# Will this change to a Trainium2 kernel pass its check?

The kernel runs 3 model parts in a row (jina, sd15, granite350) on the 8 cores of one Trainium2 chip. It is written with Tile and Bass and kept as a source tree under src/, which a build step joins into one file. The check builds it, runs it in the instruction-level simulator with the race detector on, and compares the outputs with a reference. The source before the change passes.

## The change

~~~diff
--- a/src/common/consts.py
+++ b/src/common/consts.py
@@ -1,6 +1,6 @@
 from types import SimpleNamespace
 import numpy as np
-from concourse import bass, mybir
+from concourse import mybir
 from src.common.arena import F32
 from src.common.section import Section
 ALU = mybir.AluOpType
@@ -8,40 +8,29 @@
     r = arena.consts
     c = SimpleNamespace()
     c.eye, c.ones = r.place("eye", [128, 128]), r.place("ones", [128, 128])
-    c.ramp = r.place("ramp", [128, 128], F32)
-    c.shift = r.place("shift", [128, 2], F32)
-    c.shift_row, c.own_row = r.place("shift_row", [1, 2], F32), r.place("own_row", [1, 5])
+    c.slope_row = r.place("slope_row", [1, 3])
     c.eps = {e: r.place(f"eps{e}", [128, 1], F32) for e in (1e-05, 1e-06)}
-    c.raw = [r.place(f"vec_raw{i}", [128, 128]) for i in range(2)]
-    c.vec = [r.place(f"vec{i}", [128, 128], F32) for i in range(2)]
+    c.raw = [r.place(f"vec_raw{i}", [128, 128]) for i in range(3)]
+    c.vec = [r.place(f"vec{i}", [128, n], F32) for i, n in enumerate((8, 128, 128))]
     return c
-def load_own(k):
-    c = k.const
-    shift = k.nc.inline_tensor(np.array([[0.0, 1.0], [-1.0, 0.0]], np.float32), name="parity_table")
-    k.stream.load("load_own", [
-        (c.shift_row, c.shift_row[:], shift[bass.ds(k.parity, 1), :]), (c.own_row, c.own_row[:, 0:3], k.ins["jina_slope"][:].unsqueeze(0)),
-    ])
-def spread_own(k, bank):
+def spread_slopes(k, bank):
     c, slope = k.const, k.jina.slope
-    with Section(k, "own", c.shift_row, c.own_row, c.ones, c.shift, slope, bank) as s:
-        d = s.dve(k.dve.tensor_copy(out=c.own_row[:, 3:5], in_=c.shift_row[:]))
-        k.pe.wait_ge(s.DVE, d)
-        n = s.pe(k.pe.matmul(bank[:, 0:5], lhsT=c.ones[0:1, :], rhs=c.own_row[:], start=True, stop=True))
+    with Section(k, "slopes", c.slope_row, c.ones, slope, bank) as s:
+        n = s.pe(k.pe.matmul(bank[:, 0:3], lhsT=c.ones[0:1, :], rhs=c.slope_row[:], start=True, stop=True))
         k.dve.wait_ge(s.PE, n)
         s.dve(k.dve.tensor_scalar(out=slope[:], in0=bank[:, 0:3], scalar1=-1.0, scalar2=None, op0=ALU.mult))
-        s.dve(k.dve.tensor_copy(out=c.shift[:], in_=bank[:, 3:5]))
 def make(k):
-    c = k.const
+    c, ramp = k.const, k.granite.shift
     with Section(k, "consts", *c.eps.values()) as s:
         d = s.dve(k.dve.memset(c.ones[:], 1.0))
         s.out(s.DVE, d, c.ones)
-        n = s.pool(k.pool.iota(c.ramp[:], [[1, 128]], base=0, channel_multiplier=-1, allow_small_or_imprecise_dtypes=True))
+        n = s.pool(k.pool.iota(ramp[:], [[1, 128]], base=0, channel_multiplier=-1, allow_small_or_imprecise_dtypes=True))
         for t in c.raw:
             d = s.dve(k.dve.memset(t[:], 0.0))
             s.out(s.DVE, d, t)
         k.dve.wait_ge(s.POOL, n)
-        d = s.dve(k.dve.tensor_scalar(out=c.eye[:], in0=c.ramp[:], scalar1=0.0, scalar2=None, op0=ALU.is_equal))
-        s.out(s.DVE, d, c.eye, c.ramp)
+        d = s.dve(k.dve.tensor_scalar(out=c.eye[:], in0=ramp[:], scalar1=0.0, scalar2=None, op0=ALU.is_equal))
+        s.out(s.DVE, d, c.eye, ramp)
         for e, t in c.eps.items():
             s.dve(k.dve.memset(t[:], e))
 
--- a/src/common/vectors.py
+++ b/src/common/vectors.py
@@ -1,9 +1,9 @@
 from src.common import mm
 from src.common.section import Section
 REPEATED = ("granite350_cos", "granite350_sin")
-def table(early, late):
+def table(*tiles):
     rows = {}
-    for tile, layer in enumerate((early, late)):
+    for tile, layer in enumerate(tiles):
         at = 0
         for name, widths in layer:
             rows[name] = (tile, at, widths)
@@ -27,9 +27,10 @@
 def make(k, tile, bank):
     c = k.const
     with Section(k, "vectors", c.raw[tile], c.eye, c.vec[tile], bank) as s:
-        n = s.pe(mm.turn(k, bank[:, 0:128], c.raw[tile][:], c.eye[:]))
+        cols = c.vec[tile].shape[1]
+        n = s.pe(mm.turn(k, bank[:, 0:cols], c.raw[tile][:], c.eye[:, 0:cols]))
         k.act.wait_ge(s.PE, n)
-        s.act(k.act.copy(out=c.vec[tile][:], in_=bank[:, 0:128]))
+        s.act(k.act.copy(out=c.vec[tile][:], in_=bank[:, 0:cols]))
 def tile_of(k, name):
     return k.const.vec[k.vec_rows[name][0]]
 def column(k, name, i=0, rows=128):
--- a/src/granite/keys.py
+++ b/src/granite/keys.py
@@ -30,7 +30,7 @@
 def rotation(k):
     t, c = k.granite, k.const
     cos, sin = (vectors.column(k, f"granite350_{x}") for x in ("cos", "sin"))
-    with Section(k, "g_rotation", t.rot, t.shift, t.q2, c.eye, c.vec[1]) as s:
+    with Section(k, "g_rotation", t.rot, t.shift, t.q2, c.eye, c.vec[2]) as s:
         d = s.dve(k.dve.tensor_scalar(out=t.shift[:], in0=t.shift[:], scalar1=sin, scalar2=None, op0=ALU.mult))
         k.dve.wait_ge(s.DVE, d)
         s.dve(k.dve.scalar_tensor_tensor(out=t.rot[:], in0=c.eye[:], scalar=cos, in1=t.shift[:], op0=ALU.mult, op1=ALU.add))
--- a/src/jina/attend.py
+++ b/src/jina/attend.py
@@ -4,17 +4,17 @@
 from src.common.section import Section
 ACT, ALU = mybir.ActivationFunctionType, mybir.AluOpType
 def gaps(k):
-    t, shift = k.jina, k.const.shift
-    with Section(k, "j_gaps", t.gap, shift) as s:
-        n = s.pool(k.pool.iota(t.gap[:], [[0, 2], [2, 640]], base=-512, channel_multiplier=-2, allow_small_or_imprecise_dtypes=True))
+    t = k.jina
+    with Section(k, "j_gaps", t.gap) as s:
+        n = s.pool(k.pool.iota(t.gap[:], [[1, 3], [2, 640]], base=-513, channel_multiplier=-2, allow_small_or_imprecise_dtypes=True))
         k.act.wait_ge(s.POOL, n)
-        for i in range(2):
-            s.act(k.act.activation(out=t.gap[:, i, :], in_=t.gap[:, i, :], func=ACT.Abs, bias=shift[:, i : i + 1]))
+        s.act(k.act.activation(out=t.gap[:], in_=t.gap[:], func=ACT.Abs))
 def biases(k):
     t = k.jina
+    gap = t.gap[:, bass.ds(1 - k.pool_parity, 2), :]
     with Section(k, "j_bias", t.gap, t.slope, *t.bias) as s:
         for c in range(3):
-            s.dve(k.dve.tensor_scalar(out=t.bias[c][:], in0=t.gap[:], scalar1=t.slope[:, c : c + 1], scalar2=None, op0=ALU.mult))
+            s.pool(k.pool.tensor_scalar(out=t.bias[c][:], in0=gap, scalar1=t.slope[:, c : c + 1], scalar2=None, op0=ALU.mult))
 def window(slot):
     return slice(256 - 128 * slot, 640 - 128 * slot)
 def units(p, first):
@@ -24,12 +24,11 @@
     ]
 def scores(k, u, bank):
     t = k.jina
-    rows = slice(64, 128) if u.c == 1 else slice(0, 64)
-    q, key = (t.q_c, t.k_c) if u.c == 2 else (t.q_ab, t.k_ab)
+    q, key = t.q[u.c], t.kq_c if u.c == 2 else t.k_ab
     cols = bass.ds(k.pe_parity * 384 + 128 * u.slot, 128) if u.c == 2 else slice(128 * u.slot, 128 * u.slot + 128)
     with Section(k, "j_scores", q, key, bank) as s:
         for lo, hi in ((0, 512), (512, 768)):
-            last = k.pe.matmul(bank[:, lo:hi], lhsT=q[rows, cols], rhs=key[rows, lo:hi], start=True, stop=True)
+            last = k.pe.matmul(bank[:, lo:hi], lhsT=q[:, cols], rhs=key[:, lo:hi], start=True, stop=True)
         s.pe(last)
 def weigh(k, u, bank):
     t, b = k.jina, u.b
@@ -62,18 +61,18 @@
         s.out(s.PE, n, t.p[b], diag)
 def mix(k, u):
     t, p, pt, half = k.jina, u.p, k.jina.pt[u.d], u.p.part.half
-    bank = k.ps.b6 if u.c == 2 else k.ps.b7
-    rows = slice(64, 128) if u.c == 1 else slice(0, 64)
-    out = bank[0:64, 384:512] if u.c == 2 else bank[rows, 0:128]
+    bank, at, first = ((k.ps.b7, 0, 0), (k.ps.b7, 128, 0), (k.ps.b6, 0, 128))[u.c]
     with Section(k, "j_mix", t.v, bank, *([k.const.vec[0], p.mix] if u.c else [])) as s:
-        n = s.pe(mm.acc(k, out, ((t.v[:, j, 64 * u.c : 64 * u.c + 64], pt[:, 128 * j : 128 * j + 128]) for j in range(6))))
+        v = lambda j: t.v[:, 192 * j + first : 192 * j + first + 128]
+        n = s.pe(mm.acc(k, bank[:, at : at + 128], ((v(j), pt[:, 128 * j : 128 * j + 128]) for j in range(6))))
         s.out(s.PE, n, pt)
         if u.c == 0:
             return
         blocks = 128 // half
         dst = p.mix[:, blocks * u.i : blocks * (u.i + 1), :]
-        split = lambda ap: ap.rearrange("p (s i) -> p s i", i=half)
         k.act.wait_ge(s.PE, n)
-        part, src, rows = (dst[:, :, 0:half], bank[:, 0:128], 128) if u.c == 1 else (dst[0:64, :, half : 2 * half], out, 64)
-        s.act(k.act.activation(out=part, in_=split(src), func=ACT.Identity, bias=vectors.column(k, "jina_b_v", u.c - 1, rows)))
+        low, high = slice(0, 64), slice(64, 128)
+        for rows, col, to, chunk in ((low, 0, 0, 0), (high, 128, 0, 0)) if u.c == 1 else ((low, 0, half, 1),):
+            src = bank[rows, col : col + 128].rearrange("p (s i) -> p s i", i=half)
+            s.act(k.act.activation(out=dst[rows, :, to : to + half], in_=src, func=ACT.Identity, bias=vectors.column(k, "jina_b_v", chunk)[rows]))
 
--- a/src/jina/config.py
+++ b/src/jina/config.py
@@ -9,8 +9,8 @@
     **{f"jina_b_{x}": (ALL,) for x in ("gate", "up")},
     "jina_w_down": (ALL, None),
 }
+HEAD_VECTORS = [(f"jina_b_{x}", (128, 64)) for x in "qkv"]
 VECTORS = [
-    *((f"jina_b_{x}", (128, 64)) for x in "qkv"),
     *((f"jina_{x}", (128,) * 6) for x in ("b_o", "g_a", "b_a", "b_down", "g_m", "b_m")),
     *((f"jina_b_{x}", (128,) * 3) for x in ("gate", "up")),
 ]
--- a/src/jina/load.py
+++ b/src/jina/load.py
@@ -6,6 +6,7 @@
 def keys(k):
     t, (_, _, wk), (_, _, wq) = k.jina, _weight(k, k.jina.wk, "k"), _weight(k, k.jina.wq, "q")
     k.stream.load("j_load_wk", [
+        (k.const.slope_row, k.const.slope_row[:], k.ins["jina_slope"][:].unsqueeze(0)),
         (t.wk, t.wk[:], wk[:, :, 0:128]), (t.wc, t.wc[:, :, 0:64], wk[:, :, 128:192]), (t.wc, t.wc[:, :, 64:128], wq[:, :, 128:192]),
     ], "act")
 def positions(k):
@@ -14,7 +15,7 @@
     k.stream.load("j_load_x", [(t.x[i], t.x[i][:], x[i // 3, i % 3]) for i in range(6)])
 def others(k):
     t, (_, _, wq) = k.jina, _weight(k, k.jina.wq, "q")
-    k.stream.load("j_load_wqv", [(t.wq, t.wq[:], wq[:, :, 0:128]), _weight(k, t.wv, "v")])
+    k.stream.load("j_load_wqv", [_weight(k, t.wv, "v"), (t.wq, t.wq[:], wq[:, :, 0:128])], "act")
 def own(k):
     t, ins = k.jina, k.ins
     loads, at = [], 0
--- a/src/jina/mixer.py
+++ b/src/jina/mixer.py
@@ -7,14 +7,20 @@
 def banks(k, p):
     return (k.ps.P1, k.ps.b6) if p.part.first == 0 else (k.ps.P0, k.ps.b5)
 def own_rows(k):
-    t, bank, eye = k.jina, k.ps.P1, k.const.eye
-    with Section(k, "j_own", t.xo, t.xo_t, bank, eye, k.const.vec[0]) as s:
-        for m in range(TILES):
-            last = mm.turn(k, bank[:, 128 * m : 128 * m + 96], t.xo[:, 128 * m : 128 * m + 128], eye[0:96, 0:96])
-        n = s.pe(last)
-        k.dve.wait_ge(s.PE, n)
-        view = bank[:, 0:768].rearrange("p (m r) -> p m r", m=TILES)[:, :, 0:96]
-        s.dve(k.dve.tensor_tensor(out=t.xo_t[:], in0=view, in1=vectors.columns(k, "jina_b_o", TILES, 96), op=ALU.add))
+    t, bank, eye = k.jina, k.ps.b6, k.const.eye
+    with Section(k, "j_own", t.xo, t.xo_t, bank, eye, k.const.vec[1]) as s:
+        for half in range(2):
+            if half:
+                k.pe.wait_ge(s.DVE, d)
+            for m in range(3):
+                at = 128 * (3 * half + m)
+                last = mm.turn(k, bank[:, 96 * m : 96 * m + 96], t.xo[:, at : at + 128], eye[0:96, 0:96])
+            n = s.pe(last)
+            k.dve.wait_ge(s.PE, n)
+            tiles = slice(3 * half, 3 * half + 3)
+            d = s.dve(k.dve.tensor_tensor(
+                out=t.xo_t[:, tiles], in0=bank[:, 0:288].rearrange("p (m r) -> p m r", m=3), in1=vectors.columns(k, "jina_b_o", TILES, 96)[:, tiles], op=ALU.add
+            ))
 def _added(k, s, p, n, base):
     rows = p.part.rows
     view = banks(k, p)[0][:, 0 : TILES * rows].rearrange("p (m r) -> p m r", m=TILES)
@@ -40,7 +46,7 @@
         gain=f"jina_g_{x}", bias=f"jina_b_{x}", eps=EPS, outs=outs,
     )
 def add_bias(k, p):
-    with Section(k, "j_bias_down", p.x1, k.const.vec[0]) as s:
+    with Section(k, "j_bias_down", p.x1, k.const.vec[1]) as s:
         s.dve(k.dve.tensor_tensor(out=p.x1[:], in0=p.x1[:], in1=vectors.columns(k, "jina_b_down", TILES, p.part.rows), op=ALU.add))
 def total(k, p):
     wide, _ = banks(k, p)
--- a/src/jina/plan.py
+++ b/src/jina/plan.py
@@ -12,6 +12,7 @@
     for p in (t.crit, t.rest):
         _rows(p, r)
         _feed(p, r)
+    t.gap = arena.region("jina_rows", t.crit.scratch).place("j_gap", [128, 3, 640], F32)
     t.xo = r.place("j_xo", [96, D])
     t.xo_t = r.place("j_xo_t", [128, TILES, 96], F32)
     t.y_s = r.place("s_y", [32, 640])
@@ -21,18 +22,13 @@
     t.x_t = r.place("j_x_t", [128, TILES, D])
     t.wk, t.wq, t.wc = (r.place(f"j_w{x}", [128, TILES, 128]) for x in "kqc")
     t.wv = r.place("j_wv", [128, TILES, 192])
-    at = r.used
-    t.gap = r.place("j_gap", [128, 2, 640], F32)
-    after, r.used = r.used, at
-    third = r.place("j_s2", [128, D], F32), r.place("j_p2", [128, D])
-    r.used = after
     t.slope = r.place("j_slope", [128, 3], F32)
     t.bias = [r.place(f"j_bias{c}", [128, 2, 640], F32) for c in range(3)]
-    t.k_ab, t.k_c = r.place("j_k_ab", [128, D]), r.place("j_k_c", [64, D])
-    t.q_ab, t.q_c = r.place("j_q_ab", [128, 384]), r.place("j_q_c", [64, D])
-    t.v = r.place("j_v", [128, 6, 192])
-    t.s = [*(r.place(f"j_s{i}", [128, D], F32) for i in range(2)), third[0]]
-    t.p = [*(r.place(f"j_p{i}", [128, D]) for i in range(2)), third[1]]
+    t.k_ab, t.kq_c = r.place("j_k_ab", [128, D]), r.place("j_kq_c", [128, D])
+    t.q = [r.place("j_q_a", [128, 384]), r.place("j_q_b", [128, 384]), r.place("j_q_c", [128, D])]
+    t.v = r.place("j_v", [128, 6 * 192 + 64])
+    t.s = [r.place(f"j_s{i}", [128, D], F32) for i in range(3)]
+    t.p = [r.place(f"j_p{i}", [128, D]) for i in range(3)]
     t.pt = [r.place(f"j_pt{i}", [128, D]) for i in range(2)]
     t.diag = [r.place(f"j_diag{i}", [128, 128]) for i in range(2)]
     t.low, t.sum, t.inv = ([r.place(f"j_{x}{i}", [128, 1], F32) for i in range(3)] for x in ("low", "sum", "inv"))
--- a/src/jina/qkv.py
+++ b/src/jina/qkv.py
@@ -2,62 +2,65 @@
 from src.common import mm, vectors
 from src.common.section import Section
 ACT, ALU = mybir.ActivationFunctionType, mybir.AluOpType
-def turn(k):
-    t = k.jina
-    with Section(k, "j_turn_x", *t.x, t.x_t, k.const.eye, k.ps.P0, k.ps.P1) as s:
-        _turn(k, s)
-def keys(k):
-    t = k.jina
-    with Section(k, "j_keys", t.x_t, t.wk, k.ps.P0) as s:
-        s.pe(_features(k, k.ps.P0, t.wk))
 def project(k):
+    t, ps, c = k.jina, k.ps, k.const
+    used = (*t.x, t.x_t, t.wk, t.wq, t.wc, t.wv, t.k_ab, t.kq_c, *t.q, t.v, c.eye, c.vec[0], ps.P0, ps.P1, ps.b4, ps.b5, ps.b6, ps.b7)
+    with Section(k, "j_qkv", *used) as s:
+        left = _turn(k, s, 0, None)
+        for i in range(6):
+            turned = left
+            if i < 5:
+                left = _turn(k, s, i + 1, turned)
+            else:
+                k.pe.wait_ge(s.ACT, turned[0])
+                k.pe.wait_ge(s.DVE, turned[1])
+            n = _block(k, s, i)
+            if i == 1 or i == 3:
+                k.act.wait_ge(s.PE, n)
+                s.act(k.act.copy(out=t.v[:, 192 * (i - 1) : 192 * (i + 1)], in_=(ps.b6 if i == 1 else ps.b7)[:, 0:384]))
+            if i == 3:
+                _leave(k, s, n, 0, 512)
+        mine = bass.ds(k.pe_parity * 384, 384)
+        q = s.pe(mm.acc(k, ps.b4[:, 0:384], ((t.wq[:, f, :], t.x_t[:, f, mine]) for f in range(6))))
+        _leave(k, s, n, 512, 768)
+        third = s.total[s.ACT]
+        s.act(k.act.copy(out=t.v[:, 960:1152], in_=ps.P1[:, 768:960]))
+        bias = lambda i, rows: vectors.column(k, "jina_b_q", i)[rows]
+        k.dve.wait_ge(s.PE, q)
+        for h, rows in enumerate((slice(0, 64), slice(64, 128))):
+            s.dve(k.dve.tensor_scalar(out=t.q[h][rows, :], in0=ps.b4[rows, 0:384], scalar1=bias(0, rows), scalar2=0.125, op0=ALU.add, op1=ALU.mult))
+        s.dve(k.dve.tensor_copy(out=t.v[:, 768:960], in_=ps.P0[:, 768:960]))
+        k.dve.wait_ge(s.ACT, third + 1)
+        s.dve(k.dve.tensor_scalar(out=t.q[2][0:64, :], in0=ps.P1[64:128, 0:768], scalar1=bias(1, slice(0, 64)), scalar2=0.125, op0=ALU.add, op1=ALU.mult))
+def _turn(k, s, i, left):
     t, ps = k.jina, k.ps
-    used = (t.x_t, t.wq, t.wc, t.k_ab, t.k_c, t.q_ab, t.q_c, k.const.vec[0], ps.P0, ps.P1, ps.b4)
-    with Section(k, "j_qkv", *used) as s:
-        _project(k, s)
-def _turn(k, s):
-    t, free = k.jina, []
-    for i in range(6):
-        bank = (k.ps.P0, k.ps.P1)[i % 2]
-        if i >= 2:
-            k.pe.wait_ge(*free[i - 2])
-        for f in range(6):
-            last = mm.turn(k, bank[:, 128 * f : 128 * f + 128], t.x[i][:, 128 * f : 128 * f + 128], k.const.eye[:])
+    if left:
+        k.pe.wait_ge(s.ACT, left[0])
+        k.pe.wait_ge(s.DVE, left[1])
+    at = slice(128 * i, 128 * i + 128)
+    for bank, first, count in ((ps.b4, 0, 4), (ps.b5, 4, 2)):
+        for f in range(count):
+            last = mm.turn(k, bank[:, 128 * f : 128 * f + 128], t.x[i][:, 128 * (first + f) : 128 * (first + f) + 128], k.const.eye[:])
         n = s.pe(last)
-        dst, src = t.x_t[:, :, 128 * i : 128 * i + 128], bank[:, 0:768].rearrange("p (f r) -> p f r", f=6)
-        if i % 2:
+        src = bank[:, 0 : 128 * count].rearrange("p (f r) -> p f r", f=count)
+        if first == 0:
             k.act.wait_ge(s.PE, n)
-            free.append((s.ACT, s.act(k.act.copy(out=dst, in_=src))))
+            a = s.act(k.act.copy(out=t.x_t[:, 0:4, at], in_=src))
         else:
             k.dve.wait_ge(s.PE, n)
-            free.append((s.DVE, s.dve(k.dve.tensor_copy(out=dst, in_=src))))
-def _features(k, ps, w):
-    t = k.jina
-    for a, b in ((0, 512), (512, 768)):
-        last = mm.acc(k, ps[:, a:b], ((w[:, f, :], t.x_t[:, f, a:b]) for f in range(6)))
-    return last
-def _project(k, s):
+            d = s.dve(k.dve.tensor_copy(out=t.x_t[:, 4:6, at], in_=src))
+    return a, d
+def _block(k, s, i):
     t, ps = k.jina, k.ps
-    col = lambda name, i, rows: vectors.column(k, name, i, rows)
-    s.dve(k.dve.tensor_scalar(out=t.k_ab[:], in0=ps.P0[:, 0:768], scalar1=col("jina_b_k", 0, 128), scalar2=None, op0=ALU.add))
-    mine = bass.ds(k.pe_parity * 384, 384)
-    n = s.pe(mm.acc(k, ps.b4[:, 0:384], ((t.wq[:, f, :], t.x_t[:, f, mine]) for f in range(6))))
+    at = slice(128 * i, 128 * i + 128)
+    for bank, w in ((ps.P0, t.wk), (ps.P1, t.wc)):
+        mm.acc(k, bank[:, at], ((w[:, f, :], t.x_t[:, f, at]) for f in range(6)))
+    bank, first = ((ps.b6, 0), (ps.b6, 192), (ps.b7, 0), (ps.b7, 192), (ps.P0, 768), (ps.P1, 768))[i]
+    return s.pe(mm.acc(k, bank[:, first : first + 192], ((t.x_t[:, f, at], t.wv[:, f, :]) for f in range(6))))
+def _leave(k, s, n, lo, hi):
+    t, ps = k.jina, k.ps
     k.dve.wait_ge(s.PE, n)
-    s.dve(k.dve.tensor_scalar(out=t.q_ab[:], in0=ps.b4[:, 0:384], scalar1=col("jina_b_q", 0, 128), scalar2=0.125, op0=ALU.add, op1=ALU.mult))
-    n = s.pe(_features(k, ps.P1, t.wc))
+    s.dve(k.dve.tensor_scalar(out=t.k_ab[:, lo:hi], in0=ps.P0[:, lo:hi], scalar1=vectors.column(k, "jina_b_k", 0), scalar2=None, op0=ALU.add))
     k.act.wait_ge(s.PE, n)
-    s.act(k.act.activation(out=t.k_c[:], in_=ps.P1[0:64, 0:768], func=ACT.Identity, bias=col("jina_b_k", 1, 64)))
-    k.dve.wait_ge(s.PE, n)
-    s.dve(k.dve.tensor_scalar(out=t.q_c[:], in0=ps.P1[64:128, 0:768], scalar1=col("jina_b_q", 1, 64), scalar2=0.125, op0=ALU.add, op1=ALU.mult))
-def values(k):
-    t, ps = k.jina, k.ps
-    banks = (ps.b6, ps.b7, ps.b5)
-    with Section(k, "j_values", t.x_t, t.wv, t.v, *banks) as s:
-        for i, bank in enumerate(banks):
-            for j in range(2):
-                block = slice(128 * (2 * i + j), 128 * (2 * i + j) + 128)
-                last = mm.acc(k, bank[:, 192 * j : 192 * j + 192], ((t.x_t[:, f, block], t.wv[:, f, :]) for f in range(6)))
-            n = s.pe(last)
-            k.act.wait_ge(s.PE, n)
-            s.act(k.act.copy(out=t.v[:, 2 * i : 2 * i + 2, :].rearrange("p a c -> p (a c)"), in_=bank[:, 0:384]))
+    s.act(k.act.activation(out=t.kq_c[:, lo:hi], in_=ps.P1[:, lo:hi], func=ACT.Identity, bias=vectors.column(k, "jina_b_k", 1)))
 
--- a/src/schedule.py
+++ b/src/schedule.py
@@ -28,7 +28,7 @@
     k.jina = j_plan.place(k.arena)
     k.sd15 = s_plan.place(k.arena, k.jina)
     k.granite = g_plan.place(k.arena, k.jina)
-    k.vec_rows = vectors.table(jina.VECTORS, sd15.VECTORS + granite.VECTORS)
+    k.vec_rows = vectors.table(jina.HEAD_VECTORS, jina.VECTORS, sd15.VECTORS + granite.VECTORS)
     with tc.manual_schedule():
         _begin(k)
         _jina(k)
@@ -41,36 +41,31 @@
 def _begin(k):
     name = lambda layer: [n for n, _ in layer]
     t, ps = k.jina, k.ps
+    k.pe_parity, k.pool_parity = (e.snap(e.partition_id() & 1) for e in (k.pe, k.pool))
     j_load.keys(k)
+    j_load.positions(k)
+    vectors.load(k, name(jina.HEAD_VECTORS), "act")
+    j_load.others(k)
     consts.make(k)
-    k.dve.memset(k.sd15.wcq[:, :, 640:688], 0.0)
-    k.dve.memset(t.wo_c[64:128], 0.0)
+    for view in (t.q[0][64:128], t.q[1][0:64], t.q[2][64:128], t.v[:, 1152:1216], t.wo_c[64:128], k.sd15.wcq[:, :, 640:688]):
+        k.dve.memset(view, 0.0)
     for p in (t.crit, t.rest):
         k.dve.memset(p.mix[:], 0.0)
-    k.pe_parity = k.pe.snap(k.pe.partition_id() & 1)
-    j_load.positions(k)
+    j_attend.gaps(k)
+    ffn.table(k, ffn.LOGS)
+    vectors.load(k, name(jina.VECTORS), "sp")
     k.pid = k.sp.partition_id()
-    k.parity = k.sp.snap(k.pid & 1)
-    consts.load_own(k)
-    j_load.others(k)
-    vectors.load(k, name(jina.VECTORS)[:3], "act")
-    ffn.table(k, ffn.LOGS)
-    warm(k, ps.b7, 4)
-    vectors.load(k, name(jina.VECTORS)[3:], "sp")
-    j_qkv.turn(k)
-    j_qkv.keys(k)
-    consts.spread_own(k, ps.b6)
-    j_attend.gaps(k)
-    vectors.make(k, 0, ps.b7)
     j_load.own(k)
     s_load.memory(k)
     s_load.own(k, None)
     vectors.load(k, name(sd15.VECTORS + granite.VECTORS), "sp")
     g_keys.shift_table(k)
     s_load.cross(k, None)
+    consts.spread_slopes(k, ps.b6)
+    vectors.make(k, 0, ps.b7)
+    j_attend.biases(k)
     j_qkv.project(k)
-    j_attend.biases(k)
-    j_mixer.own_rows(k)
+    vectors.make(k, 1, ps.b7)
 def _keys(k):
     next(k.keys)
 def _drip(k, n):
@@ -86,8 +81,8 @@
             j_attend.scores(k, u[n + 1], pair[(n + 1) % 2])
         if n < 9:
             j_attend.weigh(k, u[n], pair[n % 2])
-        if n == 0:
-            j_qkv.values(k)
+        if n == 1:
+            j_mixer.own_rows(k)
         if n == 7:
             g_load.past_keys(k, 0, token.drop(k))
         if 1 <= n < 10:
@@ -117,7 +112,7 @@
     exchange.scatter(k, crit.sums[:], crit.all[:])
     s_memory.make(k)
     exchange.gather(k, k.sd15.cross[:], k.sd15.pack[:], "side")
-    vectors.make(k, 1, ps.b4)
+    vectors.make(k, 2, ps.b4)
     j_mixer.total(k, crit)
     g_load.queries(k, 0, token.drop(k))
     _norm(k, j_mixer.job(k, crit, "m"), lambda: warm(k, ps.P1, 3, 512))
--- a/src/sd15/cross.py
+++ b/src/sd15/cross.py
@@ -21,7 +21,7 @@
     )
 def add_bias(k, name):
     t = k.sd15
-    with Section(k, "s_bias", t.x, k.const.vec[1]) as s:
+    with Section(k, "s_bias", t.x, k.const.vec[2]) as s:
         s.dve(k.dve.tensor_tensor(out=t.x[:], in0=t.x[:], in1=vectors.columns(k, name, TILES, ROWS), op=ALU.add))
 def total(k):
     t, bank = k.sd15, k.ps.P1
--- a/src/sd15/own.py
+++ b/src/sd15/own.py
@@ -13,7 +13,7 @@
     )
 def residual(k, y0):
     t = k.sd15
-    with Section(k, "s_residual", y0, t.x, k.const.vec[1]) as s:
+    with Section(k, "s_residual", y0, t.x, k.const.vec[2]) as s:
         s.dve(k.dve.tensor_tensor(out=t.x[:], in0=y0[:, 0:TILES, :], in1=vectors.columns(k, "sd15_b_o", TILES, ROWS), op=ALU.add))
 def _every(k):
     return k.sd15.all[:, :, 0 : TILES * ROWS].rearrange("p r (m i) -> p m r i", m=TILES)
~~~

## Review

The diff splits the vector table into three tiles and narrows c.vec[0] to 8 columns, with make() turning only those columns. The vectors.py hunk shows neither the load nor the column helpers. This read asks how load writes c.raw[tile], which tile and queue it picks, and how column and columns index c.vec.

~~~text
$ cat -n src/common/vectors.py | sed -n '1,60p'
1	from src.common import mm
2	from src.common.section import Section
3	REPEATED = ("granite350_cos", "granite350_sin")
4	def table(early, late):
5	    rows = {}
6	    for tile, layer in enumerate((early, late)):
7	        at = 0
8	        for name, widths in layer:
9	            rows[name] = (tile, at, widths)
10	            at += len(widths)
11	        assert at <= 128, at
12	    return rows
13	def load(k, names, queue):
14	    loads = []
15	    for name in names:
16	        tile, at, widths = k.vec_rows[name]
17	        raw, src, done = k.const.raw[tile], k.ins[name], 0
18	        if name in REPEATED:
19	            loads.append((raw, raw[at : at + 1, :].rearrange("a (i w) -> a i w", w=32), src[:, :].unsqueeze(1).to_broadcast([1, 4, 32])))
20	        elif len(set(widths)) == 1:
21	            loads.append((raw, raw[at : at + len(widths), 0 : widths[0]], src[:].rearrange("(a w) -> a w", w=widths[0])))
22	        else:
23	            for i, w in enumerate(widths):
24	                loads.append((raw, raw[at + i : at + i + 1, 0:w], src[done : done + w].unsqueeze(0)))
25	                done += w
26	    k.stream.load("load_vectors", loads, queue)
27	def make(k, tile, bank):
28	    c = k.const
29	    with Section(k, "vectors", c.raw[tile], c.eye, c.vec[tile], bank) as s:
30	        n = s.pe(mm.turn(k, bank[:, 0:128], c.raw[tile][:], c.eye[:]))
31	        k.act.wait_ge(s.PE, n)
32	        s.act(k.act.copy(out=c.vec[tile][:], in_=bank[:, 0:128]))
33	def tile_of(k, name):
34	    return k.const.vec[k.vec_rows[name][0]]
35	def column(k, name, i=0, rows=128):
36	    tile, at, _ = k.vec_rows[name]
37	    return k.const.vec[tile][0:rows, at + i : at + i + 1]
38	def columns(k, name, count, n):
39	    tile, at, _ = k.vec_rows[name]
40	    return k.const.vec[tile][:, at : at + count].unsqueeze(2).to_broadcast([128, count, n])
~~~

Those lines show that load fills c.raw[tile] through k.stream.load, and column reads vec at the row offset, so six head rows fit 8 columns. In the diff's _begin, the head load now precedes consts.make, which memsets every c.raw tile to zero. This grep asks where Section, the stream's load, s.out and mm.turn are defined.

~~~text
$ grep -rnE 'class |def (load|out|turn|acc|place|region|__enter__|__exit__|snap)\b' src
src/common/mm.py:1:def acc(k, out, pairs):
src/common/mm.py:6:def turn(k, out, src, eye):
src/common/section.py:1:class Section:
src/common/section.py:6:    def __enter__(self):
src/common/section.py:9:    def __exit__(self, kind, *rest):
src/common/section.py:14:    def out(self, sem, count, *tensors):
src/common/ctx.py:3:class Ctx:
src/common/arena.py:25:class Region:
src/common/arena.py:28:    def place(self, name, shape, dtype=BF16):
src/common/arena.py:36:class Arena:
src/common/arena.py:47:    def region(self, name, skip=0):
src/common/rows_out.py:4:def turn(k, y_t, y, tiles, rows, bank):
src/common/stream.py:5:class Stream:
src/common/stream.py:10:    def load(self, name, loads, queue="sp", after=None):
src/common/consts.py:7:def place(arena):
src/common/vectors.py:13:def load(k, names, queue):
src/jina/config.py:17:class Part:
src/jina/plan.py:4:def place(arena):
src/jina/attend.py:52:def turn(k, u):
src/jina/qkv.py:5:def turn(k):
src/sd15/plan.py:4:def place(arena, jina):
src/build.py:43:class Module:
src/build.py:112:            self.edit(n.lineno, line.index(n.name.encode(), line.index(b"class " if isinstance(n, ast.ClassDef) else b"def ", n.col_offset) + 4), n.name, self.prefix + n.name)
src/build.py:158:def load(name):
src/build.py:181:    def place(name):
src/granite/plan.py:4:def place(arena, jina):
~~~

The grep placed Section in src/common/section.py and Stream.load in src/common/stream.py. This read of section.py asks what leaving a Section releases on the named tiles, and what s.out does for a tile such as c.raw[0].

~~~text
$ cat -n src/common/section.py | sed -n '1,60p'
1	class Section:
2	    def __init__(self, k, name, *used):
3	        self.used, self.ended, self.done, self.total = used, [], {}, {}
4	        self.PE, self.ACT, self.DVE, self.POOL = k.sems
5	        self._body = k.tc.tile_critical(name=name, done=self.done)
6	    def __enter__(self):
7	        self._body.__enter__()
8	        return self
9	    def __exit__(self, kind, *rest):
10	        if kind is None:
11	            for sem, n in self.total.items():
12	                self.done.setdefault((sem, n), []).extend(t[:] for t in self.used)
13	        return self._body.__exit__(kind, *rest)
14	    def out(self, sem, count, *tensors):
15	        self.done.setdefault((sem, count), []).extend(t[:] for t in tensors)
16	    def _count(self, sem, inst):
17	        inst.then_inc(sem, 1)
18	        self.total[sem] = self.total.get(sem, 0) + 1
19	        return self.total[sem]
20	    def pe(self, inst):
21	        return self._count(self.PE, inst)
22	    def act(self, inst):
23	        return self._count(self.ACT, inst)
24	    def dve(self, inst):
25	        return self._count(self.DVE, inst)
26	    def pool(self, inst):
27	        return self._count(self.POOL, inst)
~~~

The grep also placed Stream.load in src/common/stream.py at line 10, the call behind both the head-vector load and the weight loads. This read asks which semaphore each load raises, and how the written tile is released to readers.

~~~text
$ cat -n src/common/stream.py | sed -n '1,60p'
1	def blocks(tensor, dst, src, width=256):
2	    n = dst.shape[-1]
3	    cut = lambda ap, a: ap[:, a : min(n, a + width)] if len(ap.shape) == 2 else ap[:, :, a : min(n, a + width)]
4	    return [(tensor, cut(dst, a), cut(src, a)) for a in range(0, n, width)]
5	class Stream:
6	    def __init__(self, k):
7	        self.k = k
8	        self.rings = {"sp": [k.tc.alloc_semaphore(f"load_sp{i}") for i in range(10)], "act": [k.tc.alloc_semaphore(f"load_act{i}") for i in range(6)]}
9	        self.turn = {"sp": 0, "act": 0}
10	    def load(self, name, loads, queue="sp", after=None):
11	        ring, done, total, own = self.rings[queue], {}, {}, {}
12	        engine = {"sp": self.k.sp, "act": self.k.act}[queue]
13	        if after is not None:
14	            engine.keepalive_nop([engine.lower_ap(after[:])])
15	        with self.k.tc.tile_critical(name=name, done=done):
16	            for tensor, dst, src in loads:
17	                if tensor.name not in own:
18	                    own[tensor.name] = ring[self.turn[queue] % len(ring)], tensor
19	                    self.turn[queue] += 1
20	                    sem = own[tensor.name][0]
21	                    if sem in total:
22	                        engine.wait_ge(sem, total[sem])
23	                sem = own[tensor.name][0]
24	                engine.dma_start(out=dst, in_=src).then_inc(sem, 16)
25	                total[sem] = total.get(sem, 0) + 16
26	            last = {}
27	            for sem, tensor in own.values():
28	                last.setdefault(sem, []).append(tensor)
29	            for sem, tensors in last.items():
30	                done[(sem, total[sem])] = [t[:] for t in tensors]
~~~

Section passes used tiles and done counts to tc.tile_critical; Stream does likewise for c.raw[0]'s loads. Neither shows who waits when the memset follows the load. Open hazards: c.raw[0] load overwritten or raced, arena overflow, j_gap sharing crit rows, ramp in granite.shift, P0 and P1 columns. This grep asks where lib defines tile_critical.

~~~text
$ grep -rnE 'def tile_critical|def manual_schedule|critical.*done|def _critical|done:' lib/concourse
(library or docs, not printed)
~~~

The Section and Stream lines answered who raises semaphores but not the placement of tiles. The diff places j_gap in region jina_rows from t.crit.scratch on and adds a third raw and vec tile, so this read asks how Region.place and Arena.region compute offsets, limits and skips, and which regions share bytes.

~~~text
$ cat -n src/common/arena.py | sed -n '1,60p'
1	from types import SimpleNamespace
2	from concourse import mybir
3	F32, BF16 = mybir.dt.float32, mybir.dt.bfloat16
4	SIZE = 212768
5	BANK = 512
6	KB = 1024
7	MAP = {
8	    "const": (0, 6),
9	    "jina_weights": (6, 27),
10	    "granite_feed": (6, 12),
11	    "tokens": (33, 0.25),
12	    "jina_rows": (33.25, 59.75),
13	    "jina_attn": (93, 66),
14	    "sd15_rows": (93, 6.25),
15	    "granite_past": (99.25, 16),
16	    "granite_wq": (119, 16),
17	    "granite_wo": (135, 16),
18	    "granite_wkv": (151, 8),
19	    "sd15_weights": (159, 31),
20	    "granite_values": (159, 16),
21	    "granite_rows": (176, 13),
22	    "granite_rotation": (206, 1.75),
23	    "granite_keys": (190, 16),
24	}
25	class Region:
26	    def __init__(self, arena, start, size):
27	        self.arena, self.start, self.size, self.used = arena, start, size, 0
28	    def place(self, name, shape, dtype=BF16):
29	        nbytes = 4 if dtype == F32 else 2
30	        for n in shape[1:]:
31	            nbytes *= n
32	        at = self.used
33	        self.used = -(-(at + nbytes) // 32) * 32
34	        assert self.used <= self.size, f"{name}: {self.used} bytes, the region has {self.size}"
35	        return self.arena.nc.alloc_sbuf_tensor_at(name, list(shape), dtype, offset=self.arena.base + self.start + at)
36	class Arena:
37	    def __init__(self, nc):
38	        self.nc = nc
39	        self.base = -(-nc.sbuf_base // 32) * 32
40	        nc.alloc_sbuf_tensor("arena", [128, SIZE], mybir.dt.uint8)
41	        self.ps = SimpleNamespace()
42	        for i in range(2):
43	            setattr(self.ps, f"P{i}", nc.alloc_psum_tensor(f"P{i}", [128, 2 * BANK], F32))
44	        for i in range(4, 8):
45	            setattr(self.ps, f"b{i}", nc.alloc_psum_tensor(f"b{i}", [128, BANK], F32))
46	        self.consts, self.tokens = self.region("const"), self.region("tokens")
47	    def region(self, name, skip=0):
48	        start, size = (int(n * KB) for n in MAP[name])
49	        assert start + size <= SIZE, name
50	        return Region(self, start + skip, size - skip)
~~~

Arena lines show fixed offsets per region with an assert, and const holds 6 KB, so aliasing is by address. The grep pointed to tile_rust.pyi line 849 for tile_critical. This read asks what tile_critical documents there about waits and done.

~~~text
$ cat -n lib/concourse/tile_rust.pyi | sed -n '846,910p'
(library or docs, not printed)
~~~

The arena lines show a region's assert and starts but not how full the Jina regions are. In jina_attn the diff puts j_kq_c and three j_q tiles in place of j_k_c, j_q_ab and j_q_c, widens j_v, gives the third j_s and j_p, so far on j_gap's bytes, bytes of their own, and moves j_gap out. This read of src/jina/plan.py asks the shapes that set the sums, and what _rows and _feed place at t.crit.scratch.

~~~text
$ cat -n src/jina/plan.py | sed -n '1,70p'
1	from types import SimpleNamespace
2	from src.common.arena import F32
3	from src.jina.config import CRIT, D, HIDDEN, REST, TILES
4	def place(arena):
5	    t = SimpleNamespace(crit=SimpleNamespace(part=CRIT), rest=SimpleNamespace(part=REST))
6	    _attention(t, arena.region("jina_attn"))
7	    w = arena.region("jina_weights")
8	    t.wo_ab, t.wo_c = (w.place(f"j_wo_{x}", [128, 4, D]) for x in ("ab", "c"))
9	    t.w_gate, t.w_up = (w.place(f"j_w_{x}", [128, TILES, HIDDEN]) for x in ("gate", "up"))
10	    t.w_down = w.place("j_w_down", [128, HIDDEN // 128, D])
11	    r = arena.region("jina_rows")
12	    for p in (t.crit, t.rest):
13	        _rows(p, r)
14	        _feed(p, r)
15	    t.xo = r.place("j_xo", [96, D])
16	    t.xo_t = r.place("j_xo_t", [128, TILES, 96], F32)
17	    t.y_s = r.place("s_y", [32, 640])
18	    return t
19	def _attention(t, r):
20	    t.x = [r.place(f"j_x{i}", [128, D]) for i in range(6)]
21	    t.x_t = r.place("j_x_t", [128, TILES, D])
22	    t.wk, t.wq, t.wc = (r.place(f"j_w{x}", [128, TILES, 128]) for x in "kqc")
23	    t.wv = r.place("j_wv", [128, TILES, 192])
24	    at = r.used
25	    t.gap = r.place("j_gap", [128, 2, 640], F32)
26	    after, r.used = r.used, at
27	    third = r.place("j_s2", [128, D], F32), r.place("j_p2", [128, D])
28	    r.used = after
29	    t.slope = r.place("j_slope", [128, 3], F32)
30	    t.bias = [r.place(f"j_bias{c}", [128, 2, 640], F32) for c in range(3)]
31	    t.k_ab, t.k_c = r.place("j_k_ab", [128, D]), r.place("j_k_c", [64, D])
32	    t.q_ab, t.q_c = r.place("j_q_ab", [128, 384]), r.place("j_q_c", [64, D])
33	    t.v = r.place("j_v", [128, 6, 192])
34	    t.s = [*(r.place(f"j_s{i}", [128, D], F32) for i in range(2)), third[0]]
35	    t.p = [*(r.place(f"j_p{i}", [128, D]) for i in range(2)), third[1]]
36	    t.pt = [r.place(f"j_pt{i}", [128, D]) for i in range(2)]
37	    t.diag = [r.place(f"j_diag{i}", [128, 128]) for i in range(2)]
38	    t.low, t.sum, t.inv = ([r.place(f"j_{x}{i}", [128, 1], F32) for i in range(3)] for x in ("low", "sum", "inv"))
39	def _rows(p, r):
40	    n, rows = p.part.name, p.part.rows
41	    p.mix = r.place(f"j_mix_{n}", [128, 8, rows])
42	    p.mix_in = r.place(f"j_mix_in_{n}", [128, 8, rows])
43	    p.x1 = r.place(f"j_x1_{n}", [128, TILES, rows], F32)
44	    p.x1_b = r.place(f"j_x1_b_{n}", [128, TILES, rows])
45	    p.all = r.place(f"j_all_{n}", [128, 8, TILES * rows])
46	    p.sums = r.place(f"j_sums_{n}", [128, 8, TILES * rows])
47	    p.y_t = r.place(f"j_y_t_{n}", [128, TILES, rows])
48	    p.y = r.place(f"j_y_{n}", [rows, D])
49	    p.z, p.c, p.w = (r.place(f"j_{x}_{n}", [128, TILES, rows], F32) for x in "zcw")
50	    p.z_b, p.q = (r.place(f"j_{x}_{n}", [128, TILES, rows]) for x in ("z_b", "q"))
51	    p.r = r.place(f"j_r_{n}", [128, 2, rows], F32)
52	def _feed(p, r):
53	    n, rows = p.part.name, p.part.count
54	    p.scratch = r.used
55	    p.big = [[r.place(f"j_f{i}{j}_{n}", [128, rows], F32) for i in range(3)] for j in range(2 if rows == 256 else 1)]
56	    p.hid = [r.place(f"j_hid{m}_{n}", [128, rows]) for m in range(3)]
~~~

The diff's _begin hunk gives the new order, but the surrounding code, where semaphores, sections and later users of gap, P0, P1 and granite.shift stand, is not shown. This read of src/schedule.py asks what _begin and the attention loop run, and whether _begin stands under manual_schedule.

~~~text
$ cat -n src/schedule.py | sed -n '20,98p'
20	from src.sd15 import load as s_load
21	from src.sd15 import memory as s_memory
22	from src.sd15 import own as s_own
23	from src.sd15 import plan as s_plan
24	FLAT = "p m r -> p (m r)"
25	def run(tc, ins, outs):
26	    k = Ctx(tc, ins, outs)
27	    k.const = consts.place(k.arena)
28	    k.jina = j_plan.place(k.arena)
29	    k.sd15 = s_plan.place(k.arena, k.jina)
30	    k.granite = g_plan.place(k.arena, k.jina)
31	    k.vec_rows = vectors.table(jina.VECTORS, sd15.VECTORS + granite.VECTORS)
32	    with tc.manual_schedule():
33	        _begin(k)
34	        _jina(k)
35	        _sd15(k)
36	        _granite(k)
37	def _norm(k, job, gap):
38	    norm.center(k, job)
39	    gap()
40	    norm.finish(k, job)
41	def _begin(k):
42	    name = lambda layer: [n for n, _ in layer]
43	    t, ps = k.jina, k.ps
44	    j_load.keys(k)
45	    consts.make(k)
46	    k.dve.memset(k.sd15.wcq[:, :, 640:688], 0.0)
47	    k.dve.memset(t.wo_c[64:128], 0.0)
48	    for p in (t.crit, t.rest):
49	        k.dve.memset(p.mix[:], 0.0)
50	    k.pe_parity = k.pe.snap(k.pe.partition_id() & 1)
51	    j_load.positions(k)
52	    k.pid = k.sp.partition_id()
53	    k.parity = k.sp.snap(k.pid & 1)
54	    consts.load_own(k)
55	    j_load.others(k)
56	    vectors.load(k, name(jina.VECTORS)[:3], "act")
57	    ffn.table(k, ffn.LOGS)
58	    warm(k, ps.b7, 4)
59	    vectors.load(k, name(jina.VECTORS)[3:], "sp")
60	    j_qkv.turn(k)
61	    j_qkv.keys(k)
62	    consts.spread_own(k, ps.b6)
63	    j_attend.gaps(k)
64	    vectors.make(k, 0, ps.b7)
65	    j_load.own(k)
66	    s_load.memory(k)
67	    s_load.own(k, None)
68	    vectors.load(k, name(sd15.VECTORS + granite.VECTORS), "sp")
69	    g_keys.shift_table(k)
70	    s_load.cross(k, None)
71	    j_qkv.project(k)
72	    j_attend.biases(k)
73	    j_mixer.own_rows(k)
74	def _keys(k):
75	    next(k.keys)
76	def _drip(k, n):
77	    for _ in range(n):
78	        next(k.drip, None)
79	def _attention(k):
80	    crit, rest = k.jina.crit, k.jina.rest
81	    u = j_attend.units(crit, 0) + j_attend.units(rest, 3)
82	    pair = (k.ps.P0, k.ps.P1)
83	    j_attend.scores(k, u[0], pair[0])
84	    for n in range(11):
85	        if n < 8:
86	            j_attend.scores(k, u[n + 1], pair[(n + 1) % 2])
87	        if n < 9:
88	            j_attend.weigh(k, u[n], pair[n % 2])
89	        if n == 0:
90	            j_qkv.values(k)
91	        if n == 7:
92	            g_load.past_keys(k, 0, token.drop(k))
93	        if 1 <= n < 10:
94	            j_attend.invert(k, u[n - 1])
95	            j_attend.turn(k, u[n - 1])
96	        if n >= 2:
97	            j_attend.mix(k, u[n - 2])
98	        if n == 4:
~~~

The stub gave only tile_critical's signature. By plan.py with the diff applied, jina_attn sums to 67008 of 67584 bytes; j_gap needs 7680 from crit.scratch, and CRIT's count is unread. schedule.py puts _begin inside manual_schedule. This grep asks what docs say of tile_critical, done and manual_schedule.

~~~text
$ grep -rnE 'tile_critical|manual_schedule|program order' docs
(library or docs, not printed)
~~~

The grep pointed to docs/trainium-docs/programming-models/02-tile.md, lines 118, 140 and 184: manual_schedule without engines= keeps the written order on each engine, and Tile still adds every wait the data needs. This read asks what a section with done= waits for on entry, and whether the memset of c.raw in consts.make follows the head load's semaphore count.

~~~text
$ cat -n docs/trainium-docs/programming-models/02-tile.md | sed -n '116,176p'
(library or docs, not printed)
~~~

Line 153 of the page says of a section with done= that Tile orders an instruction of its body behind earlier accesses to that instruction's own tensors, and that code after the section which depends on a listed tile waits until the listed value is reached. So the memset of c.raw[0] runs after the head load, which lists that tile under done=. Whether zeroed jina_b_q, jina_b_k and jina_b_v change an output depends on their values and use. This read of reference.py asks whether they are nonzero and how attention adds them.

~~~text
$ cat -n reference.py | sed -n '1,80p'
1	"""3 layers in a row; each one after the first takes a block of the output before it, and every output is returned.
2	1. One jina-bert-v2 layer on 768 positions.
3	2. One SD-1.5 transformer block layer on 256 positions, attending to 128 source positions.
4	3. One Granite-4.0-350M layer, one new token for each of 128 sequences with a cache of 256.
5	"""
6	import jax
7	import jax.numpy as jnp
8	kernel_name = 'stack_jina_sd15_granite350'
9	
10	def _draw(key, shape, scale, shift):
11	    return (shift + scale * jax.random.normal(key, shape, jnp.float32)).astype(jnp.bfloat16)
12	
13	def _angles(first, count, width, base):
14	    steps = base ** (-jnp.arange(0, width, 2, dtype=jnp.float32) / width)
15	    return jnp.arange(first, first + count, dtype=jnp.float32)[:, None] * steps[None, :]
16	
17	def setup_inputs():
18	    ks = jax.random.split(jax.random.key(0), 58)
19	    return {'jina_x': _draw(ks[0], (768, 768), 1.0, 0.0), 'jina_w_q': _draw(ks[1], (768, 768), 0.04691, 0.0), 'jina_b_q': _draw(ks[2], (768,), 0.1, 0.0), 'jina_w_k': _draw(ks[3], (768, 768), 0.04691, 0.0), 'jina_b_k': _draw(ks[4], (768,), 0.1, 0.0), 'jina_w_v': _draw(ks[5], (768, 768), 0.036084, 0.0), 'jina_b_v': _draw(ks[6], (768,), 0.1, 0.0), 'jina_w_o': _draw(ks[7], (768, 768), 0.072169, 0.0), 'jina_b_o': _draw(ks[8], (768,), 0.1, 0.0), 'jina_g_a': _draw(ks[9], (768,), 0.1, 1.0), 'jina_b_a': _draw(ks[10], (768,), 0.1, 0.0), 'jina_w_gate': _draw(ks[11], (768, 3072), 0.036084, 0.0), 'jina_b_gate': _draw(ks[12], (3072,), 0.1, 0.0), 'jina_w_up': _draw(ks[13], (768, 3072), 0.036084, 0.0), 'jina_b_up': _draw(ks[14], (3072,), 0.1, 0.0), 'jina_w_down': _draw(ks[15], (3072, 768), 0.018042, 0.0), 'jina_b_down': _draw(ks[16], (768,), 0.1, 0.0), 'jina_g_m': _draw(ks[17], (768,), 0.1, 1.0), 'ji
20	
21	def _ln(v, gain, bias, eps):
22	    c = v - jnp.mean(v, axis=-1, keepdims=True)
23	    return c * jax.lax.rsqrt(jnp.mean(c * c, axis=-1, keepdims=True) + eps) * gain + bias
24	
25	def _rms(v, gain, eps):
26	    return v * jax.lax.rsqrt(jnp.mean(v * v, axis=-1, keepdims=True) + eps) * gain
27	
28	def _turn_granite350(v, cos, sin):
29	    n = cos.shape[-1]
30	    lo, hi, rest = (v[..., :n].copy(), v[..., n:2 * n].copy(), v[..., 2 * n:].copy())
31	    return jnp.concatenate([lo * cos - hi * sin, hi * cos + lo * sin, rest], axis=-1)
32	
33	def _jina(x, w_q, b_q, w_k, b_k, w_v, b_v, w_o, b_o, g_a, b_a, w_gate, b_gate, w_up, b_up, w_down, b_down, g_m, b_m, slope):
34	    x, w_q, b_q, w_k, b_k, w_v, b_v, w_o, b_o, g_a, b_a, w_gate, b_gate, w_up, b_up, w_down, b_down, g_m, b_m, slope = (a.astype(jnp.float32) for a in (x, w_q, b_q, w_k, b_k, w_v, b_v, w_o, b_o, g_a, b_a, w_gate, b_gate, w_up, b_up, w_down, b_down, g_m, b_m, slope))
35	    q = (x @ w_q + b_q).reshape(768, 12, 1, 64)
36	    k = (x @ w_k + b_k).reshape(768, 12, 64)
37	    val = (x @ w_v + b_v).reshape(768, 12, 64)
38	    s = jnp.einsum('tkge,rke->kgtr', q, k) * 0.125
39	    gap = jnp.arange(768)[:, None] - jnp.arange(768)[None, :]
40	    s = s - slope.reshape(12, 1, 1, 1) * jnp.abs(gap).astype(jnp.float32)
41	    mix = jnp.einsum('kgtr,rke->tkge', jax.nn.softmax(s, axis=-1), val).reshape(768, 768)
42	    y = mix @ w_o + b_o
43	    x = _ln(x + y, g_a, b_a, 1e-05)
44	    hid = jax.nn.gelu(x @ w_gate + b_gate, approximate=True) * (x @ w_up + b_up)
45	    y = hid @ w_down + b_down
46	    x = _ln(x + y, g_m, b_m, 1e-05)
47	    return x.astype(jnp.bfloat16)
48	
49	def _sd15(x, mem, g_a, b_a, w_q, w_k, w_v, w_o, b_o, g_c, b_c, w_cq, w_ck, w_cv, w_co, b_co, g_m, b_m, w_gate, b_gate, w_up, b_up, w_down, b_down):
50	    x, mem, g_a, b_a, w_q, w_k, w_v, w_o, b_o, g_c, b_c, w_cq, w_ck, w_cv, w_co, b_co, g_m, b_m, w_gate, b_gate, w_up, b_up, w_down, b_down = (a.astype(jnp.float32) for a in (x, mem, g_a, b_a, w_q, w_k, w_v, w_o, b_o, g_c, b_c, w_cq, w_ck, w_cv, w_co, b_co, g_m, b_m, w_gate, b_gate, w_up, b_up, w_down, b_down))
51	    h = _ln(x, g_a, b_a, 1e-05)
52	    q = (h @ w_q).reshape(256, 8, 1, 80)
53	    k = (h @ w_k).reshape(256, 8, 80)
54	    val = (h @ w_v).reshape(256, 8, 80)
55	    s = jnp.einsum('tkge,rke->kgtr', q, k) * 0.111803399
56	    mix = jnp.einsum('kgtr,rke->tkge', jax.nn.softmax(s, axis=-1), val).reshape(256, 640)
57	    y = mix @ w_o + b_o
58	    x = x + y
59	    h = _ln(x, g_c, b_c, 1e-05)
60	    q = (h @ w_cq).reshape(256, 8, 1, 80)
61	    k = (mem @ w_ck).reshape(128, 8, 80)
62	    val = (mem @ w_cv).reshape(128, 8, 80)
63	    s = jnp.einsum('tkge,rke->kgtr', q, k) * 0.111803399
64	    mix = jnp.einsum('kgtr,rke->tkge', jax.nn.softmax(s, axis=-1), val).reshape(256, 640)
65	    y = mix @ w_co + b_co
66	    x = x + y
67	    h = _ln(x, g_m, b_m, 1e-05)
68	    hid = jax.nn.gelu(h @ w_gate + b_gate, approximate=True) * (h @ w_up + b_up)
69	    y = hid @ w_down + b_down
70	    x = x + y
71	    return x.astype(jnp.bfloat16)
72	
73	def _granite350(x, g_a, w_q, w_k, w_v, k_past, v_past, w_o, g_m, w_gate, w_up, w_down, cos, sin):
74	    x, g_a, w_q, w_k, w_v, k_past, v_past, w_o, g_m, w_gate, w_up, w_down, cos, sin = (a.astype(jnp.float32) for a in (x, g_a, w_q, w_k, w_v, k_past, v_past, w_o, g_m, w_gate, w_up, w_down, cos, sin))
75	    h = _rms(x, g_a, 1e-06)
76	    q = (h @ w_q).reshape(128, 4, 4, 64)
77	    k = (h @ w_k).reshape(128, 4, 64)
78	    val = (h @ w_v).reshape(128, 4, 64)
79	    q = _turn_granite350(q, cos[:, None, None, :], sin[:, None, None, :])
80	    k = _turn_granite350(k, cos[:, None, :], sin[:, None, :])
~~~

The read of reference.py showed that lines 19 and 35 to 37 draw jina_b_q, jina_b_k and jina_b_v with scale 0.1 and add them to q, k and val. Open are the tolerance and CRIT's count, which decides whether j_gap stays inside the crit feed. The question left is whether the comparison rejects the lost biases.

## Verdict

1. The change moves the load of the q, k, v biases into c.raw[0] ahead of consts.make. 2. Before, _begin (schedule.py 45, 56) zeroed the raw tiles first and loaded afterwards. 3. Now the load comes first and the memset of every c.raw tile follows. stream.py 24-30 lists c.raw[0] under done=; 02-tile.md 153 and 184 keep written order and add the wait. The DVE memset therefore waits for the load and then clears it. This is ordered, so no data race, and the load waits for nothing later, so no cycle shows. 4. Nothing in the new _begin reloads those names before vectors.make(k, 0, ps.b7), so c.vec[0] becomes zero and is finite. The b_q, b_k and b_v columns are lost. The b_k term is constant over keys and cancels in softmax; b_q and b_v do not. reference.py 19 and 35-37 draw them at scale 0.1, so the attention output moves. 5. Memory: jina_attn sums to 67008 of 67584 bytes from plan.py and the diff, so it fits. Six head rows fit 8 columns. 6. Open: j_gap needs 3*640*4 = 7680 bytes from crit.scratch, and CRIT's count was not read; an overlap with the rest rows would likely be ordered by Tile (line 154). Also open: granite.shift's shape, mm.turn with narrow eye, and the tolerance. 7. The lost biases weigh most: wrong values.

Forecast: wrong values.

## The check

~~~text
tile_stack_jina_sd15_granite350.py: 36 modules, 1509 lines
Relative error of output 0 in the simulator: 1.841e-01
Relative error of output 1 in the simulator: 3.377e-01
Relative error of output 2 in the simulator: 3.423e-01
E   AssertionError: relative error 1.841180e-01 > 2e-2 in output 0
E   assert 0.18411800900312256 < 0.02
1 failed
~~~

## Finding the cause

The run answered that the comparison rejects it: output 0 has relative error 1.841e-01 against 2e-2, and it fits the lost head biases. j_gap's overlap is still open. This read of src/jina/config.py asks for CRIT's rows and count, and so whether 7680 bytes from crit.scratch end before the rest rows placed in plan.py.

~~~text
$ cat -n src/jina/config.py | sed -n '1,40p'
1	HEADS4, ALL = ("core_a", "core_b"), ("core_a", "core_b", "hbm")
2	D, TILES, HIDDEN, HEAD = 768, 6, 384, 64
3	EPS = 1e-05
4	SHARDS = {
5	    **{f"jina_w_{x}": (None, HEADS4) for x in "qkv"},
6	    **{f"jina_b_{x}": (HEADS4,) for x in "qkv"},
7	    "jina_slope": (HEADS4,),
8	    **{f"jina_w_{x}": (None, ALL) for x in ("gate", "up")},
9	    **{f"jina_b_{x}": (ALL,) for x in ("gate", "up")},
10	    "jina_w_down": (ALL, None),
11	}
12	HEAD_VECTORS = [(f"jina_b_{x}", (128, 64)) for x in "qkv"]
13	VECTORS = [
14	    *((f"jina_{x}", (128,) * 6) for x in ("b_o", "g_a", "b_a", "b_down", "g_m", "b_m")),
15	    *((f"jina_b_{x}", (128,) * 3) for x in ("gate", "up")),
16	]
17	class Part:
18	    def __init__(self, name, first, count, slots):
19	        self.name, self.first, self.count, self.slots = name, first, count, slots
20	        self.rows, self.half = count // 8, count // 16
21	CRIT = Part("crit", 0, 256, (0,))
22	REST = Part("rest", 256, 512, (1, 2))
~~~

The failing output does not name a line. The order in the now changed _begin is to be confirmed in src/ itself. This read of src/schedule.py asks where the head load stands relative to consts.make, and whether anything later in _begin loads c.raw[0] again before vectors.make.

~~~text
$ cat -n src/schedule.py | sed -n '38,75p'
38	    norm.center(k, job)
39	    gap()
40	    norm.finish(k, job)
41	def _begin(k):
42	    name = lambda layer: [n for n, _ in layer]
43	    t, ps = k.jina, k.ps
44	    k.pe_parity, k.pool_parity = (e.snap(e.partition_id() & 1) for e in (k.pe, k.pool))
45	    j_load.keys(k)
46	    j_load.positions(k)
47	    vectors.load(k, name(jina.HEAD_VECTORS), "act")
48	    j_load.others(k)
49	    consts.make(k)
50	    for view in (t.q[0][64:128], t.q[1][0:64], t.q[2][64:128], t.v[:, 1152:1216], t.wo_c[64:128], k.sd15.wcq[:, :, 640:688]):
51	        k.dve.memset(view, 0.0)
52	    for p in (t.crit, t.rest):
53	        k.dve.memset(p.mix[:], 0.0)
54	    j_attend.gaps(k)
55	    ffn.table(k, ffn.LOGS)
56	    vectors.load(k, name(jina.VECTORS), "sp")
57	    k.pid = k.sp.partition_id()
58	    j_load.own(k)
59	    s_load.memory(k)
60	    s_load.own(k, None)
61	    vectors.load(k, name(sd15.VECTORS + granite.VECTORS), "sp")
62	    g_keys.shift_table(k)
63	    s_load.cross(k, None)
64	    consts.spread_slopes(k, ps.b6)
65	    vectors.make(k, 0, ps.b7)
66	    j_attend.biases(k)
67	    j_qkv.project(k)
68	    vectors.make(k, 1, ps.b7)
69	def _keys(k):
70	    next(k.keys)
71	def _drip(k, n):
72	    for _ in range(n):
73	        next(k.drip, None)
74	def _attention(k):
75	    crit, rest = k.jina.crit, k.jina.rest
~~~

The new ramp is written to k.granite.shift, and make now passes a narrow eye to mm.turn, both left open above. This grep over src asks for the lines that place or use raw, the granite shift tile and mm.turn, so that no second cause of the wrong values is missed.

~~~text
$ grep -rnE 'c\.raw|const\.raw|\.shift\b|def turn|k\.matmul|pe\.transpose|HEAD_VECTORS' src
src/schedule.py:31:    k.vec_rows = vectors.table(jina.HEAD_VECTORS, jina.VECTORS, sd15.VECTORS + granite.VECTORS)
src/schedule.py:47:    vectors.load(k, name(jina.HEAD_VECTORS), "act")
src/common/mm.py:6:def turn(k, out, src, eye):
src/common/rows_out.py:4:def turn(k, y_t, y, tiles, rows, bank):
src/common/consts.py:13:    c.raw = [r.place(f"vec_raw{i}", [128, 128]) for i in range(3)]
src/common/consts.py:23:    c, ramp = k.const, k.granite.shift
src/common/consts.py:28:        for t in c.raw:
src/common/vectors.py:17:        raw, src, done = k.const.raw[tile], k.ins[name], 0
src/common/vectors.py:29:    with Section(k, "vectors", c.raw[tile], c.eye, c.vec[tile], bank) as s:
src/common/vectors.py:31:        n = s.pe(mm.turn(k, bank[:, 0:cols], c.raw[tile][:], c.eye[:, 0:cols]))
src/jina/config.py:12:HEAD_VECTORS = [(f"jina_b_{x}", (128, 64)) for x in "qkv"]
src/jina/attend.py:51:def turn(k, u):
src/granite/plan.py:19:    t.rot, t.shift = r.place("g_rot", [128, 128]), r.place("g_shift", [128, 128], F32)
src/granite/keys.py:29:    k.stream.load("g_load_shift", [(k.granite.shift, k.granite.shift[:], table[:, :])])
src/granite/keys.py:33:    with Section(k, "g_rotation", t.rot, t.shift, t.q2, c.eye, c.vec[2]) as s:
src/granite/keys.py:34:        d = s.dve(k.dve.tensor_scalar(out=t.shift[:], in0=t.shift[:], scalar1=sin, scalar2=None, op0=ALU.mult))
src/granite/keys.py:36:        s.dve(k.dve.scalar_tensor_tensor(out=t.rot[:], in0=c.eye[:], scalar=cos, in1=t.shift[:], op0=ALU.mult, op1=ALU.add))
~~~

The first grep placed turn in src/common/mm.py at line 6, which vectors.make calls with c.eye[:, 0:cols]. Nothing printed so far shows its body. This read asks whether turn multiplies by the identity given as the moving operand, so that 8 columns of eye yield the first 8 rows of c.raw as columns.

~~~text
$ cat -n src/common/mm.py | sed -n '1,20p'
1	def acc(k, out, pairs):
2	    pairs = list(pairs)
3	    for i, (a, b) in enumerate(pairs):
4	        last = k.pe.matmul(out, lhsT=a, rhs=b, start=i == 0, stop=i == len(pairs) - 1)
5	    return last
6	def turn(k, out, src, eye):
7	    return k.pe.matmul(out, lhsT=src, rhs=eye, start=True, stop=True)
~~~

The grep and reads answered that no later line of _begin reloads c.raw[0], g_shift is [128, 128] F32, and turn multiplies by eye as rhs. CRIT's count 256 makes the feed 6*1024 + 3*512 = 7680 bytes, equal to j_gap's 3*640*4. The question is whether loading the head biases after consts.make restores the values.

The check names relative error 1.841e-01 in output 0, against 2e-2, with no race or bad read. In the changed src/schedule.py, line 47 loads jina_b_q, jina_b_k and jina_b_v into c.raw[0], and line 49 then calls consts.make, whose loop at consts.py line 28 clears every c.raw tile with a DVE memset. Tile makes that memset wait for the load, so the order is exact and the loaded rows are wiped. Line 65 then turns zeros into c.vec[0], and q and v go without their biases. The lines moved by the change set it off: before it, consts.make stood ahead of every vector load. Outputs 1 and 2 take their input from the output before them and carry the error on.

~~~diff
--- a/src/schedule.py
+++ b/src/schedule.py
@@ -44,9 +44,9 @@
     k.pe_parity, k.pool_parity = (e.snap(e.partition_id() & 1) for e in (k.pe, k.pool))
     j_load.keys(k)
     j_load.positions(k)
-    vectors.load(k, name(jina.HEAD_VECTORS), "act")
     j_load.others(k)
     consts.make(k)
+    vectors.load(k, name(jina.HEAD_VECTORS), "act")
     for view in (t.q[0][64:128], t.q[1][0:64], t.q[2][64:128], t.v[:, 1152:1216], t.wo_c[64:128], k.sd15.wcq[:, :, 640:688]):
         k.dve.memset(view, 0.0)
     for p in (t.crit, t.rest):
~~~

The memset of c.raw[0] comes first and the head load waits for it, behind the weight loads already issued on the act queue. The biases then reach c.vec[0], the three relative errors likely fall below 2e-2, and the check likely passes.

~~~text
tile_stack_jina_sd15_granite350.py: 36 modules, 1509 lines
Relative error of output 0 in the simulator: 3.979e-03
Relative error of output 1 in the simulator: 7.113e-03
Relative error of output 2 in the simulator: 7.384e-03
1 passed
~~~

The fix was run again with one part left out at a time (lines of the changed kernel):
- src/schedule.py:47: not needed, the check passes without it.
- src/schedule.py:50: needed, the last part left.

What is left of the fix, which passes:

~~~diff
--- a/src/schedule.py
+++ b/src/schedule.py
@@ -47,6 +47,7 @@
     vectors.load(k, name(jina.HEAD_VECTORS), "act")
     j_load.others(k)
     consts.make(k)
+    vectors.load(k, name(jina.HEAD_VECTORS), "act")
     for view in (t.q[0][64:128], t.q[1][0:64], t.q[2][64:128], t.v[:, 1152:1216], t.wo_c[64:128], k.sd15.wcq[:, :, 640:688]):
         k.dve.memset(view, 0.0)
     for p in (t.crit, t.rest):
~~~

## Why

In the changed src/schedule.py, `_begin` loads `jina_b_q`, `jina_b_k` and `jina_b_v` into `c.raw[0]` on the act queue, and `consts.make` then clears every `c.raw` tile with a DVE memset. No load of these names follows before `vectors.make(k, 0, ps.b7)` fills `c.vec[0]`, so the biases are lost. The check failed with relative error 1.841e-01 in output 0. With the load moved behind `consts.make`, that error was 3.979e-03 and the check passed; it also passed with the early load kept and a second load added there. The runs do not isolate the share of each bias.

In these runs, the kernel failed when the only load of the head biases stood before the memset of their tile, and held when a load stood between that memset and `vectors.make`, as in the source before the change.

Read before the verdict: src/common/vectors.py:1-60, src/common/section.py:1-60, src/common/stream.py:1-60, src/common/arena.py:1-60, lib/concourse/tile_rust.pyi:846-910, src/jina/plan.py:1-70, src/schedule.py:20-98, docs/trainium-docs/programming-models/02-tile.md:116-176, reference.py:1-80.
